# Will this change to a Trainium2 kernel pass its check?

The kernel runs 3 model parts in a row (aimv2, helium, llama1b) on the 8 cores of one Trainium2 chip. It is written with Tile and Bass and kept as a source tree under src/, which a build step joins into one file. The check builds it, runs it in the instruction-level simulator with the race detector on, and compares the outputs with a reference. The source before the change passes.

## The change

~~~diff
--- a/src/aimv2/stages.py
+++ b/src/aimv2/stages.py
@@ -2,9 +2,10 @@
 from src.aimv2 import config, front, loads
 from src.aimv2 import mlp as hidden
 from src.aimv2 import output as projection
-from src.common import norms
-from src.helium import fold
+from src.common import norms, pe
+from src.helium import angles, fold
 from src.helium import loads as h_loads
+from src.llama1b import loads as l_loads
 def attention(K):
     with K.section("aimv2_attention") as (nc, A, L, W, R):
         loads.first(nc, A, W, K.ins, K.table)
@@ -14,8 +15,12 @@
         loads.third(nc, A, W, K.ins)
         h_loads.small(nc, A, W, K.ins)
         front.run(nc, A, L, W, R)
+        angles.twice(nc, A, L, W)
     K.X.move(K.A["a_mixS"][:, :, :], K.A["a_mixT"][:, :], rearrange="R e (S t) -> S e R t", sizes=dict(R=8, S=8, t=64))
 def output(K):
+    with K.section("aimv2_wait") as (nc, A, L, W, R):
+        pe.warm(nc, A, L, 8)
+        angles.turn(nc, A, L, R)
     with K.section("aimv2_output") as (nc, A, L, W, R):
         n = projection.residual(nc, A, L, W, R)
         for g in range(2):
@@ -23,47 +28,63 @@
             if g == 0:
                 L.pe.hold(nc.sync, L.pe.n)
                 loads.fourth(nc, A, W, K.ins)
-                h_loads.raw(nc, A, W, K.ins, "q")
+                for name in ("q", "k", "v"):
+                    h_loads.raw(nc, A, W, K.ins, name)
+        pe.warm(nc, A, L, 2)
         n = projection.factor(nc, A, L, R, A["a_sq"], A["a_rs"][:, :], s, 1024, config.EPS)
         for h in range(2):
             projection.spread(nc, A, L, h, n)
-        fold.gains(nc, A, L, W)
         nc.scalar.preload_act_table_set("silu_and_others")
-        L.ends(A, pe="a_wo a_mixS a_sq ones consts", act="a_xrT a_x1 a_sq a_rs eps", dve="a_xrT a_x1 a_xg a_g a_rs h_g2 h_g")
+        L.ends(A, pe="a_wo a_mixS a_sq ones consts", act="a_xrT a_x1 a_sq a_rs eps", dve="a_xrT a_x1 a_xg a_g a_rs")
     for h in range(2):
         K.X.move(K.A[f"a_hmT{h}"][:, :, :, :], K.A[f"a_hm{h}"][:, :, :], repeat="R p k t -> S p R k t")
-def mlp(K, h, p):
-    with K.section(f"aimv2_mlp{h}{p}") as (nc, A, L, W, R):
-        n = 0
-        if p == 0:
-            for m in range(3):
-                n = hidden.up(nc, A, L, R, h, m)
-                if m == 0:
-                    L.pe.hold(nc.sync, L.pe.n)
-                    if h == 0:
-                        h_loads.raw(nc, A, W, K.ins, "k")
-                        h_loads.raw(nc, A, W, K.ins, "v")
-                        fold.chunks(nc, A, L, W, "q", range(8))
-                    else:
-                        h_loads.output(nc, A, W, K.ins)
-            L.ends(A, pe=f"a_wg a_wu a_hmT{h}", act=f"a_sil{h}", dve=f"a_sil{h}")
-            if h == 1:
-                nc.scalar.preload_act_table_set(norms.TABLES)
-        hidden.down(nc, A, L, R, h, p, n)
-        if p == 0 and h == 1:
-            fold.chunks(nc, A, L, W, "k", range(8))
-        if p == 1 and h == 1:
-            fold.chunks(nc, A, L, W, "v", range(8))
-        L.ends(A, pe=f"a_wd a_hid{h}", dve=f"a_hid{h}")
+    with K.section("helium_fold_q") as (nc, A, L, W, R):
+        fold.gains(nc, A, L, W)
+        fold.chunks(nc, A, L, W, "q", range(8))
+        L.ends(A, dve="h_g2 h_g")
+        pe.warm(nc, A, L, 10)
+def send(K, h, p):
     K.X.move(K.A[f"a_rp{h}{p}"][:, :, :, :], K.A[f"a_yp{h}{p}"][:, :, :, :].rearrange("p s k t -> p (s k t)"),
              rearrange="R p (S k t) -> S p R k t", sizes=dict(R=8, S=8, k=4, t=32))
-def close(K, h):
-    with K.section(f"aimv2_close{h}") as (nc, A, L, W, R):
+def down(K, h, p, fill=None):
+    with K.section(f"aimv2_down{h}{p}") as (nc, A, L, W, R):
+        hidden.down(nc, A, L, R, h, p, 0)
+        L.ends(A, pe=f"a_wd a_hid{h}")
+    send(K, h, p)
+def first_up(K):
+    with K.section("aimv2_up0") as (nc, A, L, W, R):
+        for m in range(3):
+            hidden.up(nc, A, L, R, 0, m)
+            if m == 1:
+                L.pe.hold(nc.sync, L.pe.n)
+                h_loads.output(nc, A, W, K.ins)
+                l_loads.small(nc, A, W, K.ins)
+                l_loads.cache(nc, A, W, K.ins, "K")
+                l_loads.weights(nc, A, W, K.ins)
+                l_loads.cache(nc, A, W, K.ins, "V")
+            if m < 2:
+                fold.chunks(nc, A, L, W, "k", range(4 * m, 4 * m + 4))
+        L.ends(A, pe="a_wg a_wu a_hmT0", act="a_sil0", dve="a_sil0 a_hid0")
+def second_up(K):
+    with K.section("aimv2_up1") as (nc, A, L, W, R):
+        for m in range(2):
+            hidden.up(nc, A, L, R, 1, m)
+            fold.chunks(nc, A, L, W, "v", range(4 * m, 4 * m + 4))
         for p in range(2):
-            s = closing.reduce(nc, A, L, R, h, p)
-        closing.norm(nc, A, L, R, h, s)
-        L.ends(A, pe=f"a_rp{h}0 a_rp{h}1 a_sq{h} ones consts", act=f"a_y{h} a_sq{h} a_rs{h} eps", dve=f"a_y{h} a_rs{h} a_x1")
-    K.X.move(K.A[f"a_uT{h}"][:, :, :, :], K.A[f"a_u{h}"][:, :, :], repeat="R p k t -> S p R k t")
+            s = closing.reduce(nc, A, L, R, 0, p)
+        hidden.up(nc, A, L, R, 1, 2)
+        nc.scalar.preload_act_table_set(norms.TABLES)
+        closing.norm(nc, A, L, R, 0, s)
+        L.ends(A, pe="a_wg a_wu a_hmT1 a_rp00 a_rp01 a_sq0 ones consts", act="a_sil1 a_y0 a_sq0 a_rs0 eps",
+               dve="a_sil1 a_hid1 a_y0 a_rs0 a_x1")
+    K.X.move(K.A["a_uT0"][:, :, :, :], K.A["a_u0"][:, :, :], repeat="R p k t -> S p R k t")
+def close(K):
+    with K.section("aimv2_close") as (nc, A, L, W, R):
+        for p in range(2):
+            s = closing.reduce(nc, A, L, R, 1, p)
+        closing.norm(nc, A, L, R, 1, s)
+        L.ends(A, pe="a_rp10 a_rp11 a_sq1 ones consts", act="a_y1 a_sq1 a_rs1 eps", dve="a_y1 a_rs1 a_x1")
+    K.X.move(K.A["a_uT1"][:, :, :, :], K.A["a_u1"][:, :, :], repeat="R p k t -> S p R k t")
 def rows(K, h):
     with K.section(f"aimv2_rows{h}") as (nc, A, L, W, R):
         closing.rows(nc, A, L, R, h)
--- a/src/helium/stages.py
+++ b/src/helium/stages.py
@@ -1,10 +1,7 @@
 from concourse import bass
-from src.helium import angles, attend as attention, output as projection, qkv, rope
-def prepare(K):
-    with K.section("helium_twice") as (nc, A, L, W, R):
-        angles.twice(nc, A, L, W)
-    with K.section("helium_angles") as (nc, A, L, W, R):
-        angles.turn(nc, A, L, R)
+from src.helium import attend as attention
+from src.helium import output as projection
+from src.helium import qkv, rope
 def part(K, p):
     with K.section(f"helium_qkv{p}") as (nc, A, L, W, R):
         a = qkv.pair(nc, A, L, R, p, 0, "act")
@@ -12,26 +9,23 @@
         rope.turn(nc, A, L, R, p, (a, d))
         qkv.values(nc, A, L, R, p, d)
         L.ends(A, pe=f"a_uT{p} h_fq h_fk h_fv h_qb consts", act="h_qb h_v", dve="h_qb h_t2 h_qr h_csT")
-def attend(K, i):
-    with K.section(f"helium_attend{i}") as (nc, A, L, W, R):
-        banks = attention.scores(nc, A, L, R, i, 0)
-        n = attention.weights(nc, A, L, R, i, banks)
-        n = attention.turn(nc, A, L, R, i, n)
-        attention.mix(nc, A, L, R, i, n, i == 0)
-        L.ends(A, pe=f"h_qr h_p{i} h_v h_pT{i} consts", act=f"h_p{i} h_stat{i} h_pT{i}", dve=f"h_p{i} h_stat{i} h_pT{i}")
+def weights(K, i):
+    with K.section(f"helium_weights{i}") as (nc, A, L, W, R):
+        attention.weights(nc, A, L, R, i, attention.scores(nc, A, L, R, i, 0))
+        L.ends(A, pe="h_qr consts", act=f"h_p{i} h_stat{i}", dve=f"h_p{i} h_stat{i}")
+def mix(K, i):
+    with K.section(f"helium_mix{i}") as (nc, A, L, W, R):
+        attention.mix(nc, A, L, R, i, attention.turn(nc, A, L, R, i, 0), i == 0)
+        L.ends(A, pe=f"h_p{i} h_v h_pT{i} consts", act=f"h_pT{i}", dve=f"h_pT{i}")
     if i == 0:
         K.X.move(K.A["h_scoutA"][:, :, :, :], K.A["h_scout"][:, :, :], repeat="R p h t -> S p R h t")
     K.X.move(K.A[f"h_mixA{i}"][:, :, :, :], K.A[f"h_mix{i}"][:, :, :], repeat="R p h t -> S p R h t")
-def first(K):
-    part(K, 0)
-    attend(K, 0)
-def second(K):
-    part(K, 1)
-def scout(K):
+def residual(K, blocks):
     with K.section("helium_residual") as (nc, A, L, W, R):
         column = bass.ds((nc.vector.partition_id() % 4) * 256, 256)
-        for i in range(3):
+        for i in blocks:
             projection.residual(nc, A, L, column, i)
+def scout(K):
     with K.section("helium_scout") as (nc, A, L, W, R):
         projection.scout(nc, A, L, R)
     K.X.move(K.A["h_x3A"][:, :, :, :], K.A["h_x3"][:, :, :], repeat="R p n t -> S p R n t")
--- a/src/llama1b/stages.py
+++ b/src/llama1b/stages.py
@@ -1,33 +1,38 @@
-from src.llama1b import cache, loads, mix, output as projection, project as projections, rope, scores
-def prepare(K):
-    with K.section("llama1b_loads") as (nc, A, L, W, R):
-        loads.small(nc, A, W, K.ins)
-        for which in ("K", "V"):
-            loads.cache(nc, A, W, K.ins, which)
-        loads.weights(nc, A, W, K.ins)
-        loads.output(nc, A, W, K.ins)
+from src.llama1b import cache, loads, mix as mixing
+from src.llama1b import output as projection
+from src.llama1b import project as projections
+from src.llama1b import rope, scores as scoring
+def constants(K):
+    with K.section("llama1b_constants") as (nc, A, L, W, R):
         cache.constants(nc, A, L)
-        cache.angles(nc, A, L, W)
+def keys(K):
+    with K.section("llama1b_keys") as (nc, A, L, W, R):
         n = [cache.pairs(nc, A, L, W, "K", c) for c in range(2)]
         for a in range(8):
             cache.turn(nc, A, L, R, a, "dve" if a % 2 else "act", n[a // 4])
+def values(K):
+    with K.section("llama1b_values") as (nc, A, L, W, R):
         for c in range(2):
             cache.pairs(nc, A, L, W, "V", c)
 def merge(K):
     with K.section("llama1b_merge") as (nc, A, L, W, R):
         for which in ("k", "v"):
             loads.side(nc, A, W, K.ins, which)
+        loads.output(nc, A, W, K.ins)
+        cache.angles(nc, A, L, W)
         for which in ("k", "v"):
             cache.merge(nc, A, L, W, which)
 def project(K):
     with K.section("llama1b_project") as (nc, A, L, W, R):
         n = rope.turn(nc, A, L, R, *projections.run(nc, A, L, R))
         rope.place(nc, A, L, R, n)
-def attend(K):
-    with K.section("llama1b_attend") as (nc, A, L, W, R):
-        new, old, n = scores.run(nc, A, L, R, 0)
-        n, d = scores.weights(nc, A, L, R, new, old, n)
-        mix.run(nc, A, L, R, mix.turn(nc, A, L, R, n), d)
+def weights(K):
+    with K.section("llama1b_weights") as (nc, A, L, W, R):
+        new, old, n = scoring.run(nc, A, L, R, 0)
+        scoring.weights(nc, A, L, R, new, old, n)
+def mix(K):
+    with K.section("llama1b_mix") as (nc, A, L, W, R):
+        mixing.run(nc, A, L, R, mixing.turn(nc, A, L, R, 0), 0)
 def output(K):
     with K.section("llama1b_output") as (nc, A, L, W, R):
         projection.parts(nc, A, L, R, 0)
--- a/src/schedule.py
+++ b/src/schedule.py
@@ -1,35 +1,47 @@
 from src.aimv2 import config as a_config
-from src.aimv2 import stages as a_stages
+from src.aimv2 import stages as aimv2
 from src.common import consts, kit
 from src.helium import config as h_config
-from src.helium import stages as h_stages
+from src.helium import stages as helium
 from src.llama1b import config as l_config
-from src.llama1b import stages as l_stages
+from src.llama1b import stages as llama
 def run(tc, ins, outs):
     K = kit.Kit(tc, ins, (consts.TENSORS, a_config.TENSORS, h_config.TENSORS, l_config.TENSORS))
     with K.exchanges():
-        a_stages.attention(K)
-        a_stages.output(K)
-        for h in range(2):
-            a_stages.mlp(K, h, 0)
-            a_stages.mlp(K, h, 1)
-        h_stages.prepare(K)
-        l_stages.prepare(K)
-        for h in range(2):
-            a_stages.close(K, h)
-            a_stages.rows(K, h)
-        h_stages.first(K)
-        h_stages.second(K)
-        h_stages.scout(K)
-        l_stages.merge(K)
-        h_stages.attend(K, 1)
-        h_stages.attend(K, 2)
-        l_stages.project(K)
-        l_stages.attend(K)
-        for i in range(3):
-            h_stages.output(K, i)
-        l_stages.output(K)
-        l_stages.total(K)
+        aimv2.attention(K)
+        llama.constants(K)
+        aimv2.output(K)
+        aimv2.first_up(K)
+        aimv2.down(K, 0, 0)
+        aimv2.down(K, 0, 1)
+        aimv2.second_up(K)
+        aimv2.down(K, 1, 0)
+        aimv2.down(K, 1, 1)
+        helium.part(K, 0)
+        llama.keys(K)
+        aimv2.close(K)
+        helium.weights(K, 0)
+        aimv2.rows(K, 0)
+        helium.mix(K, 0)
+        aimv2.rows(K, 1)
+        helium.residual(K, (0,))
+        helium.scout(K)
+        llama.merge(K)
+        helium.part(K, 1)
+        llama.project(K)
+        helium.weights(K, 1)
+        helium.weights(K, 2)
+        llama.weights(K)
+        helium.mix(K, 1)
+        helium.mix(K, 2)
+        helium.residual(K, (1, 2))
+        llama.values(K)
+        helium.output(K, 0)
+        llama.mix(K)
+        llama.output(K)
+        helium.output(K, 1)
+        helium.output(K, 2)
+        llama.total(K)
         nc = K.nc
         nc.sync.dma_start(out=outs[0][:, :].rearrange("(i p) n -> p i n", p=128), in_=K.A["a_y0A"][:, :, :])
         for i in range(3):
~~~

## Review

The diff reorders sections in src/schedule.py and builds everything from kit.Kit with the four TENSORS tables. The question for src/common/kit.py is how K.A places memory and what K.section does on entering.

~~~text
$ cat -n src/common/kit.py | sed -n '1,80p'
1	from contextlib import contextmanager
2	from concourse.mybir import EngineType as E
3	from src.common import arena, consts, exchange, lanes, ring, stream
4	RECEIVED = ("a_mixS", "a_hmT0", "a_hmT1", "a_rp00", "a_rp01", "a_rp10", "a_rp11", "a_uT0", "a_uT1", "a_y0A", "h_scoutA", "h_x3A",
5	            "h_mixA0", "h_mixA1", "h_mixA2", "h_y1A0", "h_y1A1", "h_y1A2", "l_rp")
6	class Kit:
7	    def __init__(self, tc, ins, tables):
8	        self.tc, self.nc, self.ins = tc, tc.nc, ins
9	        self.A = arena.Arena(self.nc)
10	        self.A.plan(*tables)
11	        self.table = self.nc.inline_tensor(consts.table(), "consts")
12	        self.L = lanes.Lanes(tc, 12)
13	        self.W, self.R = stream.Stream(self.nc, self.A, self.L), ring.Ring(self.A, range(7))
14	        self.X = None
15	    @contextmanager
16	    def exchanges(self):
17	        ordered = {E.PE, E.Activation, E.DVE, E.Pool}
18	        with self.tc.manual_schedule(engines=ordered), exchange.opened(self.tc, [self.A[n][:] for n in RECEIVED], 24) as self.X:
19	            yield
20	    @contextmanager
21	    def section(self, name):
22	        with self.L.section(name):
23	            self.W.open()
24	            self.R.open()
25	            self.A.ready.clear()
26	            yield self.nc, self.A, self.L, self.W, self.R
~~~

kit.py shows Kit planning memory with arena.Arena.plan, one stream, one ring over range(7), and A.ready cleared on entering each section at line 25. The question for src/common/arena.py, imported at kit.py line 3, is where tiles get their bytes.

~~~text
$ cat -n src/common/arena.py | sed -n '1,70p'
1	from src.common import layout
2	from src.common.dtypes import BF, F32
3	BASE = 16512
4	def width(shape, dtype):
5	    n = 2 if dtype == BF else 4
6	    for s in shape[1:]:
7	        n *= s
8	    return (n + 31) // 32 * 32
9	class Arena:
10	    def __init__(self, nc):
11	        self.nc, self.end, self.t, self.ready = nc, BASE, {}, {}
12	        self.banks = [nc.alloc_psum_tensor(f"bank{i}", (128, 512), F32) for i in range(8)]
13	    def place(self, name, shape, dtype=BF):
14	        t = self.nc.alloc_sbuf_tensor_at(name, tuple(shape), dtype, offset=self.end)
15	        self.end += width(shape, dtype)
16	        self.t[name] = t
17	        return t
18	    def plan(self, *tables):
19	        todo = {name: (shape, dtype) for table in tables for name, shape, dtype in table}
20	        for generations in layout.REGIONS:
21	            start = top = self.end
22	            for names in generations:
23	                self.end = start
24	                for name in names:
25	                    self.place(name, *todo.pop(name))
26	                top = max(top, self.end)
27	            self.end = top
28	        for name, (shape, dtype) in todo.items():
29	            self.place(name, shape, dtype)
30	    def __getitem__(self, name):
31	        return self.t[name]
32	    def f32(self, b):
33	        return self.banks[b][:, :]
34	    def bf16(self, b):
35	        return self.banks[b][:, :].bitcast(BF)
~~~

arena.py lines 20-27 show that the generations of one layout.REGIONS entry start at the same byte, so their tiles share memory. The question for src/common/layout.py, named at arena.py line 1, is which tiles of the reordered sections share bytes.

~~~text
$ cat -n src/common/layout.py | sed -n '1,40p'
1	REGIONS = (
2	    (("a_x", "a_hs", "a_hT", "a_wq", "a_wk", "a_wv", "a_qT", "a_kT", "a_v", "a_p", "a_pT", "a_mixT"),
3	     ("a_yp00", "a_yp01", "a_yp10", "a_yp11", "a_sil0", "a_sil1", "a_hid0", "a_hid1", "l_K2", "l_V", "l_w")),
4	    (("a_wo",),
5	     ("l_KT", "l_wo")),
6	    (("h_wq", "h_wk", "h_wv"),
7	     ("h_qb", "h_t2", "h_qr", "h_p0", "h_p1", "h_p2", "l_wk", "h_x2", "l_pT", "l_dg", "l_vx", "l_M", "l_kn")),
8	    (("l_K",),
9	     ("h_pT0", "h_pT1", "h_pT2", "l_p", "l_wv", "a_rows0")),
10	    (("a_wg", "a_wu", "a_wd"),
11	     ("l_V2", "l_yp", "l_y2", "l_qk", "l_v")),
12	)
~~~

layout.py shows l_wk and l_kn in one region with h_wq, h_wk, h_wv (lines 6-7), l_wv in one with l_K (lines 8-9), l_V and l_K2 in one with attention tiles (lines 2-3). The diff moves l_loads into aimv2_up0; the question for src/llama1b/loads.py is which tiles each load writes.

~~~text
$ cat -n src/llama1b/loads.py | sed -n '1,60p'
1	def small(nc, A, W, ins):
2	    W.load("l_g", ins["llama1b_g_a"][:].rearrange("(r q n) -> q r n", r=8, n=2), part=A["l_g"][:, :].rearrange("q (r n) -> q r n", n=2))
3	    for c, name in enumerate(("llama1b_cos", "llama1b_sin")):
4	        W.load("l_cs", ins[name][0:1, :].to_broadcast((16, 32)), part=A["l_cs"][:, c, :], key=("l_cs", c))
5	def cache(nc, A, W, ins, which):
6	    src = ins[f"llama1b_{which.lower()}_past"][:, 0, :, :].rearrange("b (p j) e -> p b j e", j=4)
7	    for c in range(2):
8	        part = slice(8 * c, 8 * c + 8)
9	        W.load("l_" + which, src[:, part, :, :], part=A["l_" + which][:, part, :, :], key=("l_" + which, c))
10	def weights(nc, A, W, ins):
11	    for n in range(2):
12	        W.load("l_w", ins["llama1b_w_q"][:, :].rearrange("(r q n) m -> q n r m", r=8, n=2)[:, n, :, :], part=A["l_w"][:, n::2, 0:256], key=("l_w", n))
13	def side(nc, A, W, ins, which):
14	    W.load("l_w" + which, ins["llama1b_w_" + which][:, :].rearrange("(r q n) m -> q r (n m)", r=8, n=2),
15	           part=A["l_w" + which][:, :, :].rearrange("q (r n) m -> q r (n m)", n=2))
16	def output(nc, A, W, ins):
17	    w = ins["llama1b_w_o"][:, :].rearrange("(a p) n -> p a n", p=128)
18	    for c in range(2):
19	        W.load("l_wo", w[:, c, :], part=A["l_wo"][:, c, :], key=("l_wo", c))
~~~

loads.py shows l_wk and l_wv written in side, hence in llama1b_merge, while l_K, l_V, l_w, l_g, l_cs are loaded in aimv2_up0. The diff passes count 0 across sections and calls L.pe.hold and L.ends; the question for src/common/lanes.py, imported at kit.py line 3, is what those order.

~~~text
$ cat -n src/common/lanes.py | sed -n '1,80p'
1	from contextlib import contextmanager
2	class Lane:
3	    def __init__(self, home, name):
4	        self.home, self.sem, self.n, self.seen = home, home.tc.alloc_semaphore(name), 0, {}
5	    def up(self, ins, by=1):
6	        ins.then_inc(self.sem, by)
7	        self.n += by
8	        return self.n
9	    def hold(self, engine, n):
10	        if n > self.seen.get(engine.engine, 0):
11	            engine.wait_ge(self.sem, n)
12	            self.seen[engine.engine] = n
13	    def last(self, *tensors):
14	        self.home.done.setdefault((self.sem, self.n), []).extend(t[:] for t in tensors)
15	class Lanes:
16	    def __init__(self, tc, loads):
17	        self.tc, self.done = tc, None
18	        self.pe, self.act, self.dve, self.pool = (Lane(self, n) for n in ("pe", "act", "dve", "pool"))
19	        self.loads = [Lane(self, f"load{i}") for i in range(loads)]
20	    def ends(self, A, **names):
21	        for lane, text in names.items():
22	            getattr(self, lane).last(*(A[name] for name in text.split()))
23	    @contextmanager
24	    def section(self, name):
25	        lanes = [self.pe, self.act, self.dve, self.pool, *self.loads]
26	        for lane in lanes:
27	            lane.n, lane.seen = 0, {}
28	        self.done = {}
29	        with self.tc.tile_critical(name=name, done=self.done):
30	            yield
31	            for lane in lanes:
32	                if lane.n:
33	                    self.done.setdefault((lane.sem, lane.n), [])
34	        self.done = None
~~~

lanes.py lines 24-34 reset each lane per section and pass done to tile_critical; whether that clears semaphores is open. llama1b_keys and llama1b_values now come apart from the loads of l_K and l_V. The question for src/llama1b/cache.py, imported in the diff, is who reads l_K and who writes l_K2, l_KT, l_V2, with which waits.

~~~text
$ cat -n src/llama1b/cache.py | sed -n '1,80p'
1	from src.common import consts, evac, pe
2	def constants(nc, A, L):
3	    L.pool.up(nc.gpsimd.memset(A["l_Q"][:, :], 0.0))
4	    L.pool.up(nc.gpsimd.memset(A["l_ones"][:, :], 1.0))
5	    L.pool.last(A["l_Q"], A["l_ones"])
6	def angles(nc, A, L, W):
7	    W.hold(nc.gpsimd, ("l_cs", 0), ("l_cs", 1))
8	    for c in range(2):
9	        L.pool.up(nc.gpsimd.tensor_copy(out=A["l_cos"][:, c, :], in_=A["l_cs"][:, 0, :]))
10	        L.pool.up(nc.gpsimd.tensor_scalar_mul(A["l_sin"][:, c, :], A["l_cs"][:, 1, :], 1.0 if c else -1.0))
11	    L.pool.last(A["l_cs"], A["l_cos"], A["l_sin"])
12	def merge(nc, A, L, W, which):
13	    W.hold(nc.gpsimd, "l_w" + which)
14	    at = 256 if which == "k" else 320
15	    L.pool.up(nc.gpsimd.tensor_copy(out=A["l_w"][:, :, at:at + 64], in_=A["l_w" + which][:, :, :]))
16	    L.pool.last(A["l_w"], A["l_w" + which])
17	def pairs(nc, A, L, W, which, c):
18	    W.hold(nc.vector, ("l_" + which, c))
19	    src = A["l_" + which][:, 8 * c:8 * c + 8, :, :].rearrange("p (a two) j e -> p a two j e", two=2)
20	    n = L.dve.up(nc.vector.tensor_copy(out=A[f"l_{which}2"][:, 4 * c:4 * c + 4, :, :, :].rearrange("p a j two e -> p a two j e"), in_=src))
21	    L.dve.last(A["l_" + which], A[f"l_{which}2"])
22	    return n
23	def turn(nc, A, L, R, a, on, at):
24	    L.dve.hold(nc.tensor, at)
25	    bank = R.take(nc.tensor)
26	    out = A.f32(bank)
27	    n = L.pe.up(pe.turn(nc, [out[:, j * 128:(j + 1) * 128] for j in range(4)],
28	                        [A["l_K2"][:, a, j, :, :].rearrange("p two e -> p (two e)") for j in range(4)], consts.get(A, "ident")))
29	    lane = L.dve if on == "dve" else L.act
30	    L.pe.hold(nc.vector if on == "dve" else nc.scalar, n)
31	    evac.copy(nc, L, on, A["l_KT"][:, a, :], out)
32	    R.free(bank, lane)
33	    lane.last(A["l_KT"])
34	    L.pe.last(A["l_K2"], A["consts"])
~~~

cache.py line 18 calls W.hold on DVE for the l_K or l_V load and line 20 copies on DVE; line 7 does likewise for l_cs on Pool, all now sections after the load. The question for src/common/stream.py, imported at kit.py line 3, is what W.hold does with a load of an earlier section.

~~~text
$ cat -n src/common/stream.py | sed -n '1,80p'
1	class Stream:
2	    def __init__(self, nc, A, lanes):
3	        self.nc, self.A, self.lanes = nc, A, lanes
4	        self.at, self.ticket, self.past = 0, {}, set()
5	    def open(self):
6	        self.past |= set(self.ticket)
7	        self.ticket = {}
8	    def load(self, name, src, part=None, key=None, queue=None):
9	        engine = queue or self.nc.sync
10	        lane = self.lanes.loads[self.at % len(self.lanes.loads)]
11	        self.at += 1
12	        if lane.n:
13	            lane.hold(engine, lane.n)
14	        dst = self.A[name][:] if part is None else part
15	        lane.up(engine.dma_start(out=dst, in_=src), 16)
16	        self.ticket[key or name] = (lane, lane.n)
17	        lane.last(self.A[name])
18	    def hold(self, engine, *keys):
19	        for key in keys:
20	            assert key in self.ticket or key in self.past, key
21	            if key in self.ticket:
22	                lane, n = self.ticket[key]
23	                lane.hold(engine, n)
~~~

stream.py lines 18-23 make hold a no-op for a load of an earlier section, so l_K, l_V, l_cs rest on tile_critical and on done. The diff also splits helium attention and passes count 0 to attention.turn. The question for src/helium/attend.py is which engine writes h_p, h_stat and h_pT, with which counts and banks.

~~~text
$ cat -n src/helium/attend.py | sed -n '1,75p'
1	from concourse import mybir
2	from src.common import consts, evac, pe
3	ALU = mybir.AluOpType
4	ACT = mybir.ActivationFunctionType
5	X = mybir.AxisListType.X
6	def scores(nc, A, L, R, i, at):
7	    L.dve.hold(nc.tensor, at)
8	    n, tok, out = (i + 1) * 128, slice(i * 128, (i + 1) * 128), []
9	    for h in range(2):
10	        bank = R.take(nc.tensor)
11	        s = A.f32(bank)
12	        nc.tensor.matmul(s[:, 0:n], A["h_qr"][:, 1 + h, tok], A["h_qr"][:, 0, 0:n], start=True, stop=False)
13	        last = nc.tensor.matmul(s[:, tok], consts.get(A, "ident"), consts.get(A, "mask"), start=False, stop=True)
14	        out.append((bank, L.pe.up(last)))
15	    return out
16	def weights(nc, A, L, R, i, banks):
17	    n, st, e = (i + 1) * 128, A[f"h_stat{i}"], []
18	    for h, (bank, at) in enumerate(banks):
19	        s = A.f32(bank)[:, 0:n]
20	        L.pe.hold(nc.vector, at)
21	        m = L.dve.up(nc.vector.tensor_reduce(out=st[:, 0, h:h + 1], in_=s, axis=X, op=ALU.max, negate=True))
22	        L.dve.last(A.banks[bank])
23	        L.dve.hold(nc.scalar, m)
24	        e.append(L.act.up(nc.scalar.activation(out=A[f"h_p{i}"][:, h, :], in_=s, func=ACT.Exp, bias=st[:, 0, h:h + 1],
25	                                               accum_out=st[:, 1, h:h + 1])))
26	        R.free(bank, L.act)
27	    L.act.hold(nc.vector, e[1])
28	    r = L.dve.up(nc.vector.reciprocal(out=st[:, 2, :], in_=st[:, 1, :]))
29	    L.dve.hold(nc.vector, r)
30	    for h in range(2):
31	        p = A[f"h_p{i}"][:, h, :]
32	        n = L.dve.up(nc.vector.tensor_scalar(out=p, in0=p, scalar1=st[:, 2, h:h + 1], scalar2=None, op0=ALU.mult))
33	    return n
34	def turn(nc, A, L, R, i, at):
35	    L.dve.hold(nc.tensor, at)
36	    m, out = 2 * (i + 1), A[f"h_pT{i}"][:, :, :, :].rearrange("p j h t -> p (j h t)")
37	    for a in range(0, m, 4):
38	        blocks, bank = range(a, min(a + 4, m)), R.take(nc.tensor)
39	        n = L.pe.up(pe.turn(nc, [A.f32(bank)[:, (c - a) * 128:(c - a + 1) * 128] for c in blocks],
40	                            [A[f"h_p{i}"][:, c % 2, (c // 2) * 128:(c // 2) * 128 + 128] for c in blocks], consts.get(A, "ident")))
41	        on = "dve" if a else "act"
42	        L.pe.hold(nc.vector if a else nc.scalar, n)
43	        evac.copy(nc, L, on, out[:, a * 128:blocks[-1] * 128 + 128], A.f32(bank)[:, 0:len(blocks) * 128])
44	        R.free(bank, L.dve if a else L.act)
45	    return L.act.n, L.dve.n
46	def mix(nc, A, L, R, i, at, scout):
47	    L.act.hold(nc.tensor, at[0])
48	    L.dve.hold(nc.tensor, at[1])
49	    bank = R.take(nc.tensor)
50	    out = A.f32(bank)[:, 0:256].rearrange("p (h t) -> p h t", h=2)
51	    n = L.pe.up(pe.group(nc, out, ((A["h_v"][:, j, :], A[f"h_pT{i}"][:, j, :, :]) for j in range(i + 1))))
52	    L.pe.hold(nc.vector, n)
53	    if scout:
54	        L.dve.up(nc.vector.tensor_copy(out=A["h_scout"][:, :, :], in_=out[:, :, 1:32:2]))
55	        L.dve.last(A["h_scout"])
56	    L.dve.up(nc.vector.tensor_copy(out=A[f"h_mix{i}"][:, :, :], in_=out))
57	    R.free(bank, L.dve)
58	    L.dve.last(A[f"h_mix{i}"])
~~~

attend.py lines 24-40 show ACT then DVE writing h_p and PE reading it after an L.dve.hold that is void at count 0; line 43 writes h_pT0 over l_K on ACT. Both now rest on tile_critical, called at lanes.py line 29. The question is where lib/concourse defines it and its use of done.

~~~text
$ grep -rnE 'tile_critical|done_at|def .*critical|critical_done|done: |overlaps?\(' lib/concourse
(library or docs, not printed)
~~~

The grep placed the declaration of tile_critical, with done as a map of semaphore and count to access patterns, at lib/concourse/tile_rust.pyi line 849. The question for lines 845 to 924 of that file is when a listed tensor counts as released.

~~~text
$ cat -n lib/concourse/tile_rust.pyi | sed -n '845,924p'
(library or docs, not printed)
~~~

Lines 845-924 of tile_rust.pyi gave a signature alone and did not show how done releases tensors, so that point stays open. The diff splits llama attention and passes 0 twice where counts n and d stood. The question for src/llama1b/scores.py is which tensors weights writes, and under which lanes it lists them.

~~~text
$ cat -n src/llama1b/scores.py | sed -n '1,75p'
1	from concourse import mybir
2	from src.common import consts, pe
3	from src.llama1b import config
4	ALU = mybir.AluOpType
5	ACT = mybir.ActivationFunctionType
6	X = mybir.AxisListType.X
7	def run(nc, A, L, R, at):
8	    L.dve.hold(nc.tensor, at)
9	    new, old = R.take(nc.tensor), R.take(nc.tensor)
10	    q = [A["l_Q"][:, a * 64:a * 64 + 64] for a in range(8)]
11	    pe.group(nc, A.f32(new)[0:64, 0:1], ((q[a], A["l_kn"][:, a:a + 1]) for a in range(8)))
12	    n = L.pe.up(pe.group(nc, A.f32(old)[0:64, :], ((q[a], A["l_KT"][:, a, :]) for a in range(8))))
13	    L.pe.last(A["l_Q"], A["l_kn"], A["l_KT"])
14	    return new, old, n
15	def weights(nc, A, L, R, new, old, at):
16	    st, p, s, sn = A["l_stat"], A["l_p"], A.f32(old)[0:64, :], A.f32(new)[0:64, 0:1]
17	    one = consts.get(A, "ident", 64)[:, 0:64]
18	    L.pe.hold(nc.vector, at)
19	    n = L.dve.up(nc.vector.tensor_reduce(out=st[:, 0:1], in_=s, axis=X, op=ALU.max))
20	    L.dve.up(nc.vector.tensor_copy(out=st[:, 1:2], in_=sn))
21	    R.free(new, L.dve)
22	    L.dve.last(A.banks[old])
23	    L.dve.hold(nc.vector, L.dve.n)
24	    n = L.dve.up(nc.vector.tensor_scalar(out=st[:, 2:3], in0=st[:, 0:1], scalar1=st[:, 1:2], scalar2=-config.SCALE, op0=ALU.max, op1=ALU.mult))
25	    L.dve.hold(nc.scalar, n)
26	    L.act.up(nc.scalar.activation(out=p[:, :], in_=s, func=ACT.Exp, bias=st[:, 2:3], scale=config.SCALE, accum_out=st[:, 3:4]))
27	    R.free(old, L.act)
28	    e = L.act.up(nc.scalar.activation(out=st[:, 4:5], in_=st[:, 1:2], func=ACT.Exp, bias=st[:, 2:3], scale=config.SCALE))
29	    L.act.hold(nc.vector, e)
30	    L.dve.hold(nc.vector, L.dve.up(nc.vector.tensor_tensor(out=st[:, 5:6], in0=st[:, 3:4], in1=st[:, 4:5], op=ALU.add)))
31	    L.dve.hold(nc.vector, L.dve.up(nc.vector.reciprocal(out=st[:, 6:7], in_=st[:, 5:6])))
32	    n = L.dve.up(nc.vector.tensor_scalar(out=p[:, :], in0=p[:, :], scalar1=st[:, 6:7], scalar2=None, op0=ALU.mult))
33	    d = L.dve.up(nc.vector.tensor_scalar(out=A["l_dg"][:, :], in0=one, scalar1=st[:, 4:5], scalar2=st[:, 6:7], op0=ALU.mult, op1=ALU.mult))
34	    L.act.last(A["l_p"], A["l_stat"])
35	    L.dve.last(A["l_p"], A["l_stat"], A["l_dg"], A["consts"])
36	    return n, d
~~~

scores.py lines 34-35 list l_p and l_stat under ACT and DVE and l_dg under DVE, so the split there is declared. Still open from the diff are helium.residual(K, (0,)) ahead of helium.scout, and the added pe.warm. The question for src is which lines touch h_x2, which call or define warm, and which name a fixed PSUM bank.

~~~text
$ grep -rnE 'h_x2|warm|f32\([0-9A-Z]|bf16\([0-9A-Z]|banks\[' src
src/aimv2/mlp.py:14:    L.pe.hold(nc.scalar, banks[0][1])
src/aimv2/mlp.py:15:    n = L.act.up(nc.scalar.activation(out=sil, in_=A.f32(banks[0][0])[0:w, 0:256], func=ACT.Silu))
src/aimv2/mlp.py:16:    R.free(banks[0][0], L.act)
src/aimv2/mlp.py:17:    L.pe.hold(nc.vector, banks[1][1])
src/aimv2/mlp.py:19:    n = L.dve.up(nc.vector.tensor_tensor(out=A[f"a_hid{h}"][0:w, m, :], in0=sil, in1=A.f32(banks[1][0])[0:w, 0:256], op=ALU.mult))
src/aimv2/mlp.py:20:    R.free(banks[1][0], L.dve)
src/aimv2/front.py:6:    pe.warm(nc, A, L, 9)
src/aimv2/front.py:12:        pe.warm(nc, A, L, fill)
src/aimv2/front.py:39:        pe.warm(nc, A, L, 1)
src/aimv2/attend.py:10:    L.dve.last(A.banks[bank])
src/common/arena.py:33:        return self.banks[b][:, :]
src/common/arena.py:35:        return self.banks[b][:, :].bitcast(BF)
src/common/layout.py:7:     ("h_qb", "h_t2", "h_qr", "h_p0", "h_p1", "h_p2", "l_wk", "h_x2", "l_pT", "l_dg", "l_vx", "l_M", "l_kn")),
src/common/ring.py:7:        bank = self.banks[self.at % len(self.banks)]
src/common/ring.py:15:        lane.last(self.A.banks[bank])
src/common/pe.py:11:def warm(nc, A, L, count):
src/common/pe.py:13:    out = A.f32(SPARE).rearrange("p (a b) -> p a b", a=4)
src/common/pe.py:17:    L.pe.last(ones, A.banks[SPARE])
src/llama1b/scores.py:22:    L.dve.last(A.banks[old])
src/helium/config.py:10:    ("h_v", (128, 3, 128), BF), ("h_x2", (128, 3, 256), BF),
src/helium/output.py:5:    L.dve.up(nc.vector.tensor_copy(out=A["h_x2"][:, i, :], in_=A["a_y0A"][:, i + 1, column]))
src/helium/output.py:6:    L.dve.last(A["h_x2"], A["a_y0A"])
src/helium/output.py:12:        last = pe.group(nc, out[:, n * 16:(n + 1) * 16], [(A["h_x2"][0:32, 0, n::2], consts.get(A, "odd", 32))] + pairs)
src/helium/output.py:18:    L.pe.last(A["h_wo"], A["h_scoutA"], A["h_x2"], A["consts"])
src/helium/output.py:24:    L.dve.up(nc.vector.tensor_tensor(out=A[f"h_y1{i}"][:, :], in0=out, in1=A["h_x2"][:, i, :], op=ALU.add))
src/helium/output.py:26:    L.dve.last(A[f"h_y1{i}"], A["h_x2"])
src/helium/attend.py:22:        L.dve.last(A.banks[bank])
~~~

The grep showed scout reading h_x2 in block 0 alone (output.py line 12), after residual wrote it on DVE (line 5), and warm on bank SPARE, listed at pe.py line 17; the value of SPARE was not shown. Inner rules of tile_critical and the fold, closing and exchange code remain unread. The question for the check is whether the reordered and split sections hold under the race detector.

## Verdict

1. The change reorders sections, splits both attentions and the llama preparation, and moves loads into aimv2_up0. 2. Lane counts restart per section (lanes.py 26-27), and stream.py 20-23 skips holds on earlier loads. Before, counts ordered h_p, l_p and l_dg inside one section; now the done lists do. 3. helium: h_p and h_stat are written on ACT and DVE (attend.py 24-32) and listed under both by the diff. llama: scores.py 34-35 lists l_p, l_stat and l_dg. Count 0 in turn and mix is therefore likely harmless. 4. Shared bytes weigh most: h_pT0 and a_rows0 lie over l_K (layout.py 8-9, arena.py 20-27). l_K is read on DVE and listed (cache.py 20-21) in llama.keys, which the new order puts before aimv2.rows and helium.mix; the ACT write of h_pT0 (attend.py 43) comes later. l_wk and l_wv are loaded in llama.merge, after the folds and keys. l_KT comes after aimv2.output, and l_V2 after the last down. 5. Residual of block 0 precedes scout, which reads block 0 alone (output.py 12). 6. pe.warm lists its bank (pe.py 17); the value of SPARE against ring range(7) is unread. 7. Open: how tile_critical tracks overlapping addresses, the lists in fold.py and closing, and the queue order of the exchanges. No line read makes one of them fire, so a pass is likely.

Forecast: passes.

## The check

~~~text
tile_stack_aimv2_helium_llama1b.py: 43 modules, 1300 lines
Relative error of output 0 in the simulator: 3.955e-03
Relative error of output 1 in the simulator: 6.541e-03
Relative error of output 2 in the simulator: 7.869e-03
1 passed
~~~

## What the pass rests on

The kernel passed, with relative errors of at most 7.869e-03. Safety looks to rest on llama.keys standing before the sections that write h_pT0 and a_rows0 over l_K (layout.py 8-9). The question for src is the shapes of l_K, h_pT0, h_pT1, h_pT2, l_p, l_wv and a_rows0, and which lines use a_rows0.

~~~text
$ grep -rnE '"l_K"|h_pT|"l_p"|"l_wv"|a_rows|^SPARE' src
src/aimv2/stages.py:92:    K.X.move(K.A["a_y0A"][:, 2 * h:2 * h + 2, :], K.A[f"a_rows{h}"][:, :], repeat="R (i t) n -> S (R t) i n", sizes=dict(i=2, t=16))
src/aimv2/config.py:22:        (f"a_u{_h}", (128, 8, 16 + 16 * _h), BF), (f"a_uT{_h}", (128, 8, 8, 16 + 16 * _h), BF), (f"a_rows{_h}", (32, 1024), BF),
src/aimv2/close.py:34:        L.dve.up(nc.vector.tensor_copy(out=A[f"a_rows{h}"][:, c * 512:(c + 1) * 512], in_=A.f32(bank)[0:32, :]))
src/aimv2/close.py:36:    L.dve.last(A[f"a_rows{h}"])
src/common/layout.py:8:    (("l_K",),
src/common/layout.py:9:     ("h_pT0", "h_pT1", "h_pT2", "l_p", "l_wv", "a_rows0")),
src/common/pe.py:1:SPARE = 7
src/llama1b/mix.py:6:    n = L.pe.up(pe.turn(nc, [out[:, j * 64:(j + 1) * 64] for j in range(4)], [A["l_p"][:, j * 128:(j + 1) * 128] for j in range(4)],
src/llama1b/mix.py:29:    L.pe.last(A["l_p"], A["l_V2"], A["l_pT"], A["l_vx"], A["l_dg"], A["consts"])
src/llama1b/config.py:6:    ("l_w", (128, 16, 384), BF), ("l_wk", (128, 16, 64), BF), ("l_wv", (128, 16, 64), BF), ("l_wo", (128, 2, 2048), BF),
src/llama1b/config.py:8:    ("l_K", (128, 16, 4, 64), BF), ("l_V", (128, 16, 4, 64), BF), ("l_K2", (128, 8, 4, 2, 64), BF), ("l_V2", (128, 8, 4, 2, 64), BF),
src/llama1b/config.py:12:    ("l_vx", (64, 2, 64), BF), ("l_stat", (64, 8), F32), ("l_p", (64, 512), BF), ("l_pT", (128, 4, 64), BF),
src/llama1b/scores.py:16:    st, p, s, sn = A["l_stat"], A["l_p"], A.f32(old)[0:64, :], A.f32(new)[0:64, 0:1]
src/llama1b/scores.py:34:    L.act.last(A["l_p"], A["l_stat"])
src/llama1b/scores.py:35:    L.dve.last(A["l_p"], A["l_stat"], A["l_dg"], A["consts"])
src/helium/stages.py:19:        L.ends(A, pe=f"h_p{i} h_v h_pT{i} consts", act=f"h_pT{i}", dve=f"h_pT{i}")
src/helium/config.py:15:    TENSORS += [(f"h_stat{_i}", (128, 3, 2), F32), (f"h_p{_i}", (128, 2, _n), BF), (f"h_pT{_i}", (128, _i + 1, 2, 128), BF),
src/helium/attend.py:36:    m, out = 2 * (i + 1), A[f"h_pT{i}"][:, :, :, :].rearrange("p j h t -> p (j h t)")
src/helium/attend.py:51:    n = L.pe.up(pe.group(nc, out, ((A["h_v"][:, j, :], A[f"h_pT{i}"][:, j, :, :]) for j in range(i + 1))))
~~~

The grep gave l_K as 8192 bytes per partition (16*4*64*2) and a_rows0 at 512+1024+1536+1024+2048 = 6144 from the same start, 2048 bytes long, on 32 partitions, written on DVE (close.py line 34). The question is whether the order of llama.keys before aimv2.rows(K, 0) is what keeps l_K intact.

The place of llama.keys before aimv2.rows(K, 0) in src/schedule.py guards l_K. a_rows0 takes bytes 6144 to 8191 of the region that l_K fills (layout.py 8-9), so the DVE copy at close.py line 34 overwrites part of the second half of l_K on partitions 0 to 31. With llama.keys moved just behind the rows section, the DVE copy for c = 1 at cache.py line 20 should read bytes last written through a_rows0, and the check should report a bad read. No wait restores the lost bytes.

~~~diff
--- a/src/schedule.py
+++ b/src/schedule.py
@@ -18,10 +18,10 @@
         aimv2.down(K, 1, 0)
         aimv2.down(K, 1, 1)
         helium.part(K, 0)
-        llama.keys(K)
         aimv2.close(K)
         helium.weights(K, 0)
         aimv2.rows(K, 0)
+        llama.keys(K)
         helium.mix(K, 0)
         aimv2.rows(K, 1)
         helium.residual(K, (0,))
~~~

Bad read: the simulator should stop at the DVE tensor_copy in cache.py line 20 for c = 1, because part of l_K was last written through a_rows0; the message likely says potentially conflicting with.

~~~text
tile_stack_aimv2_helium_llama1b.py: 43 modules, 1300 lines
E   concourse.bass_interp.WorkerFailure: Worker process crashed during simulation: 1 (exit code 1), 2 (exit code 1), 3 (exit code 1), 4 (exit code 1), 5 (exit code 1), 6 (exit code 1), 7 (exit code 1)
E   Worker 1 raised RuntimeError: Attempt to read data for sbuf tensor timed_kernel/l_K_136 (id: 48) accessed memory that's potentially conflicting with
E     - timed_kernel/a_rows0_142 (debug: Some(OpDebugInfo(OpDebugInfoData { op_name: None, tensorizer_id: None, filename: Some("tile_stack_aimv2_helium_llama1b.py"), lineno: Some(651), bass_funcname: Some("common_arena__Arena.place"), kernel_name: Some("test_tile_stack_aimv2_helium_llama1b:timed_kernel"), 
E    [len(self.mem_ids) = 140]
E   caused by RuntimeError: in instruction I-1371: OpDebugInfo(OpDebugInfoData { op_name: None, tensorizer_id: None, filename: Some("tile_stack_aimv2_helium_llama1b.py"), lineno: Some(1004), bass_funcname: Some("llama1b_cache__pairs"), kernel_name: Some("test_tile_stack_aimv2_helium_llama1b:timed_kernel"), 
E   (The other workers' errors are in this exception's `raised`, and on stderr.)
1 failed
~~~

## Why

src/common/layout.py lines 8-9 place a_rows0 in the region of l_K, and by the shapes printed it takes bytes 6144 to 8191 of l_K's 8192 per partition, on 32 partitions. The changed src/schedule.py keeps llama.keys, whose DVE copy at src/llama1b/cache.py line 20 reads l_K, ahead of aimv2.rows(K, 0), whose DVE copy at src/aimv2/close.py line 34 writes a_rows0; that kernel passed. With llama.keys moved behind the rows section, worker 1 stopped in pairs on l_K, potentially conflicting with a_rows0. The runs do not isolate h_pT0, which shares l_K's start, nor the split attention sections and their done lists. In these runs, the kernel passed with pairs reading l_K before the rows section that writes a_rows0 over part of its bytes, and failed with that read placed after it.

Read before the verdict: src/common/kit.py:1-80, src/common/arena.py:1-70, src/common/layout.py:1-40, src/llama1b/loads.py:1-60, src/common/lanes.py:1-80, src/llama1b/cache.py:1-80, src/common/stream.py:1-80, src/helium/attend.py:1-75, lib/concourse/tile_rust.pyi:845-924, src/llama1b/scores.py:1-75.
